# Will this change to a Trainium2 kernel pass its check?

The kernel runs 3 model parts in a row (commandr, nemotron, minicpmd) on the 8 cores of one Trainium2 chip. It is written with Tile and Bass and kept as a source tree under src/, which a build step joins into one file. The check builds it, runs it in the instruction-level simulator with the race detector on, and compares the outputs with a reference. The source before the change passes.

## The change

~~~diff
--- a/src/commandr/attention.py
+++ b/src/commandr/attention.py
@@ -13,7 +13,7 @@
         self.s, self.e = {}, {}
     def scores(self, i, heads, n):
         q, keys = self.qkv.qT, (i + 1) * P
-        s = self.k.bank(n, "scores")
+        s = self.k.bank("scores", at=n)
         for x, h in enumerate(heads):
             accumulate(self.k, s[:, x * keys : (x + 1) * keys], [(q[:, h, token_tile(i)], self.qkv.kT[:, :keys])])
         self.s[i, heads[0]] = s[:, : len(heads) * keys].rearrange("p (h k) -> p h k", h=len(heads))
@@ -44,7 +44,7 @@
         k, v = self.k, self.qkv.v
         if not hasattr(self, "mix"):
             self.mix = k.tile("mix", [P, HEADS, T])
-        o = k.bank(n, "weigh")
+        o = k.bank("weigh", at=n)
         for i in range(TT):
             accumulate(k, o[:, token_tile(i)], [(v[:, j, :], self.pT[:, h, block_of(i, j), :]) for j in range(i + 1)])
         copy = k.act.copy if h % 2 == 0 else k.dve.tensor_copy
--- a/src/commandr/mlp.py
+++ b/src/commandr/mlp.py
@@ -5,13 +5,11 @@
 class Mlp:
     def __init__(self, k, norm):
         self.k, self.norm, self.acc = k, norm, {}
-    def gate_bank(self, m):
-        return 2 + m % 2
     def project(self, kind, m, c0=0, c1=KC, alloc=True):
         group = group_of(m)
         col, per = (m - GROUPS[group][0]) * P, KC // PARTS[group]
         if alloc and c0 == 0:
-            self.acc[kind, m] = self.k.bank(self.gate_bank(m) if kind == "g" else 7, kind)
+            self.acc[kind, m] = self.k.bank(kind, i=m)
         return accumulate(
             self.k, self.acc[kind, m][:, :T],
             [(self.k.w[kind, group, c // per][:, c % per, col : col + P], self.norm.hT[c // 8][:, c % 8, :])
@@ -30,8 +28,8 @@
         self.k.dve.tensor_tensor(hid_out, self.s_s[:], u[:], op=ALU.mult)
     def hidden(self, m, hid_out, scale=False):
         k, group, norm = self.k, group_of(m), self.norm
-        gate = self.acc["g", m] = k.bank(self.gate_bank(m), "g")
-        up = self.acc["u", m] = k.bank(6 + (m + 1) % 2, "u")
+        gate = self.acc["g", m] = k.bank("g", i=m)
+        up = self.acc["u", m] = k.bank("u", i=m)
         g_s, s_s, u_s = (self.scratch(name) for name in ("g_s", "s_s", "u_s"))
         w = {kind: [k.w[kind, group, part][:] for part in range(PARTS[group])] for kind in "gu"}
         hT = [t[:] for t in norm.hT]
--- a/src/commandr/norm.py
+++ b/src/commandr/norm.py
@@ -24,14 +24,14 @@
         self.g_rows = k.tile("g_rows", [KG, D // KG])
         k.stream.rows(k.act, self.g_rows[:], k.ins["g_a"][:].rearrange("(b f) -> b f", b=KG))
     def spread_gain(self, n):
-        self.g_turned = self.k.bank(n, "gain", (P, 8, KG), BF16)
+        self.g_turned = self.k.bank("gain", (P, 8, KG), BF16, at=n)
         columns_of_rows(self.k, self.g_turned, self.g_rows, 8)
     def keep_gain(self):
         turned = self.g_turned[:].rearrange("p c b -> p b c")
         self.k.act.copy(self.g_f[:], turned)
         self.k.dve.tensor_copy(self.g[:], turned.unsqueeze(3).to_broadcast([P, KG, 8, RUN]))
     def warm_up(self, n, count, on=None):
-        keep_warm(self.k, count, self.k.bank(n, "warm")[:], on=None if on is None else on[:, :512])
+        keep_warm(self.k, count, self.k.bank("warm", at=n)[:], on=None if on is None else on[:, :512])
     def total(self, i, dve, act):
         k, xt = self.k, self.k.x[i]
         xc = self.xc[i] = k.tile(f"xc{i % 2}", [P, D])
@@ -54,7 +54,7 @@
     def centred(self, i):
         return self.xc[i][:].rearrange("t (b p c) -> t b c p", b=KG, c=8)
     def turn(self, i, b, n):
-        tp = self.tp[i, b] = self.k.bank(n, "xT", (P, 8, P), BF16)
+        tp = self.tp[i, b] = self.k.bank("xT", (P, 8, P), BF16, at=n)
         turn(self.k, [(tp[:, j, :], self.centred(i)[:, b, j, :]) for j in range(8)])
     def turn_dve(self, i, b):
         xT, xv = self.k.tile("xT", [P, 8, P]), self.centred(i)
@@ -81,7 +81,7 @@
     def split(self):
         self.spread.split(self.rstd[:])
     def broadcast(self, n):
-        bc = self.k.bank(n, "rstd_bc")
+        bc = self.k.bank("rstd_bc", at=n)
         self.spread.spread(bc[:, :T])
         self.k.dve.tensor_copy(self.rstd_bc[:], bc[:, :T])
     def take_power(self):
--- a/src/commandr/output.py
+++ b/src/commandr/output.py
@@ -12,8 +12,8 @@
         self.k, self.wino = k, wino
         self.all, self.sent = {}, {}
     def open(self):
-        self.wino.open_banks(OWN, ((0, 1), (4, 5)))
-        self.acc = self.k.bank(3, "mix2")
+        self.wino.open_banks(OWN)
+        self.acc = self.k.bank("mix2")
     def pairs(self, h, i, cols=slice(0, NO), cores=range(N_CORES)):
         return [(self.all[h][:, r, token_tile(i)], self.k.wo[h][:, r, cols]) for r in cores]
     def readers(self, h, instructions):
@@ -39,7 +39,6 @@
     def keep(self):
         self.x_mix = self.k.tile("x_mix", [P, NO], F32)
         self.k.dve.tensor_tensor(self.x_mix[:], self.acc[:], self.k.xres["xres2"][:, 0, :], op=ALU.add)
-LAST_BANKS = {2: (2, 3), 3: (6, 7), 4: (0, 1), 5: (2, 4)}
 class Down:
     def __init__(self, k, wino, mix):
         self.k, self.wino, self.mix = k, wino, mix
@@ -57,7 +56,7 @@
         return [self.wino.banks[g, i][:] for i in range(2)]
     def first_tiles_theirs(self, ready, behind):
         k, wino = self.k, self.wino
-        wino.open_banks(PARTNER, ((2, 3), (6, 7)))
+        wino.open_banks(PARTNER)
         self.common = k.tile("common_sums", [P, 3, HALF_N], F32)
         self.rest = k.tile("rest", [P, 2, 2, HALF_N], F32)
         sent = [k.tile(f"sent{g}", [P, 2, 2, HALF_N]) for g in PARTNER]
@@ -115,7 +114,7 @@
         return [(self.hid_all[m][:, r, token_tile(2)], self.k.wd[m][:, r, cols]) for m in range(FC) for r in range(DIE)]
     def last_tile_theirs(self, n):
         k, (_, first, width) = self.k, PIECES[n]
-        acc = k.bank(LAST_BANKS[n][0], f"theirs{n}")
+        acc = k.bank("theirs", i=n)
         sent, out = k.tile(f"sent{n}", [P, 1, width]), acc[:, :width]
         pairs = self.last_tile(slice(first, first + width))
         sum_and_store(k, f"their_piece{n}", [(pairs, out, lambda: k.dve.tensor_copy(sent[:, 0], out))], [acc],
@@ -124,7 +123,7 @@
     def finish(self, n, got):
         k, (_, first, width) = self.k, PIECES[n]
         rest = self.mix.x_mix[:, first : first + width]
-        acc = k.bank(LAST_BANKS[n][1], f"piece{n}")
+        acc = k.bank("piece", i=n)
         own, out = k.tile(f"fin_own{n}", [P, 1, width]), acc[:, :width]
         pairs = self.last_tile(slice(NO + first, NO + first + width))
         sum_and_store(
--- a/src/commandr/pair.py
+++ b/src/commandr/pair.py
@@ -2,7 +2,6 @@
 from src.common.base import ACT, ALU, F32, P
 from src.commandr.config import T
 HALF_T = T // 2
-PAIR_BANKS = {"g": (0, 1, 3, 4), "u": (5, 6, 2, 7)}
 PAIR_PLACES = {1: (0, 0), 6: (0, 1), 2: (1, 0), 3: (1, 1), 5: (2, 0), 4: (2, 1), 7: (3, 0)}
 class Pair:
     def __init__(self, k, norm):
@@ -29,7 +28,7 @@
         seven.form(self.k, "T", [self.weights(kind)])
     def half(self, kind, out=None):
         k, rstd = self.k, self.norm.rstd_bc
-        banks = [k.bank(b, f"pair_{kind}") for b in PAIR_BANKS[kind]]
+        banks = k.space.all_banks(f"pair_{kind}")
         product = lambda n: banks[PAIR_PLACES[n][0]][:, HALF_T * PAIR_PLACES[n][1] : HALF_T * (PAIR_PLACES[n][1] + 1)]
         scratch = k.tile("pair_scratch", [P, 4, HALF_T], F32)
         value = k.tile(f"pair_{kind}", [P, 2, 2, HALF_T], F32)
--- a/src/commandr/plan.py
+++ b/src/commandr/plan.py
@@ -1,4 +1,4 @@
-from src.common.arena import SMALL_END, family, in_kb
+from src.common.arena import SMALL_END, Plan, family, in_kb
 from src.common.base import KB
 _SMALL = 198.5
 _PLACES = {
@@ -28,4 +28,11 @@
            | family("fin", 0, 0, 38, 40.25, 42.5, 44.5) | family("fin_own", 28, 29, 182.5, 182.78125, 183.0625, 183.3125))
 PLACES = in_kb(_PLACES | _PIECES)
 SMALL = (int(_SMALL * KB) + 768, SMALL_END)
+BANKS = {
+    "q": (0, 2, 4), "kv": (1, 3, 5),
+    "g": (2, 3), "u": (7, 6), "pair_g": (0, 1, 3, 4), "pair_u": (5, 6, 2, 7),
+    "products0": (2, 3), "products1": (6, 7), "products2": (0, 1), "products3": (4, 5), "mix2": (3,),
+    "theirs": (0, 2, 2, 6), "piece": (1, 4, 3, 7),
+}
+PLAN = Plan(PLACES, SMALL, BANKS)
 
--- a/src/commandr/products.py
+++ b/src/commandr/products.py
@@ -1,7 +1,6 @@
 from src.common import seven
 from src.common.base import N_CORES, P
 from src.commandr.config import FC, NO, token_tile
-GROUPS_N = 4
 GROUP_N = NO // 2
 HALF_N = GROUP_N // 2
 PARTNER, OWN = (0, 1), (2, 3)
@@ -11,10 +10,9 @@
 class Products:
     def __init__(self, k):
         self.k, self.s, self.t, self.banks = k, {}, {}, {}
-    def open_banks(self, groups, numbers):
-        for g, pair in zip(groups, numbers):
-            for i in range(2):
-                self.banks[g, i] = self.k.bank(pair[i], f"products{g}")
+    def open_banks(self, groups):
+        for g in groups:
+            self.banks[g, 0], self.banks[g, 1] = self.k.space.all_banks(f"products{g}")
     def product(self, g, n):
         i, k = {2: (0, 0), 3: (0, 1), 1: (0, 2), 6: (0, 3), 4: (1, 0), 5: (1, 2), 7: (1, 3)}[n]
         return self.banks[g, i][:, HALF_N * k : HALF_N * (k + 1)]
--- a/src/commandr/qkv.py
+++ b/src/commandr/qkv.py
@@ -17,14 +17,14 @@
         return self.norm.hT[g][:, c, token_tile(i)]
     def project_kv(self, i, g, k=True, v=True):
         if (i, "kv") not in self.acc:
-            self.acc[i, "kv"] = self.k.bank(2 * i + 1, "kv")
+            self.acc[i, "kv"] = self.k.bank("kv", i=i)
         part = slice(0 if k else 1, 2 if v else 1)
         accumulate(self.k, self.acc[i, "kv"][:, part.start * P : part.stop * P],
                    [(self.activations(i, g, c), self.k.wkv[g][:, part, c, :]) for c in range(8)],
                    first=k and g == 0, last=v and g == KG - 1)
     def project_q(self, i, g, c0=0, c1=8):
         if (i, "q") not in self.acc:
-            self.acc[i, "q"] = self.k.bank(2 * i, "q")
+            self.acc[i, "q"] = self.k.bank("q", i=i)
         accumulate(self.k, self.acc[i, "q"][:],
                    [(self.activations(i, g, c), self.k.wq[g][c // 4][:, c % 4, :]) for c in range(c0, c1)],
                    first=g + c0 == 0, last=g == KG - 1 and c1 == 8)
@@ -55,7 +55,7 @@
             k.dve.tensor_tensor(rot[:, h0 : h0 + n, :], a[:, :n].rearrange("p h i e -> p h (i e)"),
                                 b[:, :n].rearrange("p h i e -> p h (i e)"), op=ALU.add)
     def transpose(self, i, n):
-        tp = self.k.bank(n, "rotT", (P, HEADS + 1, P), BF16)
+        tp = self.k.bank("rotT", (P, HEADS + 1, P), BF16, at=n)
         turn(self.k, [(tp[:, h, :], self.rot[i][:, h, :]) for h in (HEADS, *range(HEADS))])
         self.k.act.copy(self.kT[:, token_tile(i)], tp[:, HEADS, :])
         self.k.dve.tensor_copy(self.qT[:, :, token_tile(i)], tp[:, :HEADS, :])
--- a/src/commandr/schedule.py
+++ b/src/commandr/schedule.py
@@ -8,12 +8,12 @@
 from src.commandr.norm import Norm
 from src.commandr.output import Collect, Down, Mix
 from src.commandr.pair import Pair
-from src.commandr.plan import PLACES, SMALL
+from src.commandr.plan import PLAN
 from src.commandr.products import Products
 from src.commandr.qkv import Qkv
 class Commandr(Layer):
     def __init__(self, program, out):
-        super().__init__(program, "commandr", PLACES, SMALL, out)
+        super().__init__(program, "commandr", PLAN, out)
         self.x, self.w, self.wkv, self.wq, self.wo, self.wd, self.xres = [None] * TT, {}, {}, {}, {}, {}, {}
         self.norm = Norm(self)
         self.qkv = Qkv(self, self.norm)
@@ -54,7 +54,7 @@
         mlp.hidden(2, self.own[0][:], scale=True)
         for h, n in zip(HEAD_LIST, (0, 1, 4, 5)):
             att.weigh(h, n)
-        self.last_ex = Exchange(self, self.gathered([5, 6]), sems=(0, 0), stream="b", count_own=1)
+        self.last_ex = Exchange(self, self.gathered([5, 6]), sems=(0, 0), stream="last hidden", count_own=1)
         for h in HEAD_LIST:
             self.mix.sent[h] = self.ex.gather(2 + h, att.mix[:, h, :])
         self.ex.to_die([2 + HEADS], [self.own[0][:]])
@@ -114,7 +114,7 @@
         down.sums(2)
     def first_tiles_theirs(self):
         self.last_ex.own_sends_out()
-        self.fin = Collect(self, stream="c")
+        self.fin = Collect(self, stream="output")
         for n, sent in enumerate(self.down.first_tiles_theirs(ready=3, behind=(1, 1, 1, 1, 0, 0, 0))):
             self.fin.ex.to_partner(n, sent)
         self.fin.ex.close()
--- a/src/common/arena.py
+++ b/src/common/arena.py
@@ -1,5 +1,6 @@
 from collections import deque
 from math import prod
+from typing import NamedTuple
 from concourse import mybir
 from src.common.base import BF16, F32, KB, P
 SBUF_BYTES = 212736
@@ -17,16 +18,18 @@
     return {f"{name}{n}": at for n, at in enumerate(places)}
 def in_kb(places):
     return {name: int(kb * KB) for name, kb in places.items()}
+class Plan(NamedTuple):
+    places: dict
+    small: tuple
+    banks: dict
 class Arena:
     def __init__(self, ctx, tc):
         self.sbuf = ctx.enter_context(tc.sbuf_pool(name="arena", bufs=1))
         self.psum = ctx.enter_context(tc.psum_pool(name="banks", bufs=1))
-    def space(self, owner, places, small):
-        return Space(self, owner, places, small)
 class Space:
-    def __init__(self, arena, owner, places, small):
-        self.arena, self.owner, self.places = arena, owner, dict(places)
-        self.next, self.end = small
+    def __init__(self, arena, owner, plan):
+        self.arena, self.owner, self.places, self.banks = arena, owner, dict(plan.places), plan.banks
+        self.next, self.end = plan.small
     def tile(self, name, shape, dtype=BF16):
         size = prod(shape[1:]) * mybir.dt.size(dtype)
         if name not in self.places:
@@ -37,11 +40,14 @@
         assert at % ALIGN == 0 and at + size <= SBUF_BYTES, f"{self.owner}: {name} at {at}, {size} bytes"
         key = f"{self.owner}_{name}"
         return self.arena.sbuf.tile(list(shape), dtype, name=key, tag=key, offset=at)
-    def bank(self, n, name, shape=(P, 512), dtype=F32):
+    def bank(self, name, shape=(P, 512), dtype=F32, i=0, at=None):
+        n = self.banks[name][i % len(self.banks[name])] if at is None else at
         key = f"{self.owner}_{name}"
         return self.arena.psum.tile(list(shape), dtype, name=key, tag=f"bank{n}_{key}", offset=n * BANK_BYTES)
-    def turns(self, *banks):
-        return Turns(self, banks)
+    def all_banks(self, name):
+        return [self.bank(name, i=i) for i in range(len(self.banks[name]))]
+    def turns(self, name):
+        return Turns(self, self.banks[name])
 class Turns:
     def __init__(self, space, banks):
         self.space, self.free, self.kept = space, deque(banks), {}
@@ -51,7 +57,7 @@
             self.kept[name] = n
         else:
             self.free.append(n)
-        return self.space.bank(n, name, shape, dtype)
+        return self.space.bank(name, shape, dtype, at=n)
     def drop(self, name):
         self.free.append(self.kept.pop(name))
 
--- a/src/common/constants.py
+++ b/src/common/constants.py
@@ -1,8 +1,8 @@
-from src.common.arena import SBUF_BYTES, SMALL_END
-from src.common.base import ALU, BF16, F32, P
+from src.common.arena import SBUF_BYTES, SMALL_END, Plan, Space
+from src.common.base import ALU, F32, P
 class Constants:
     def __init__(self, arena, nc):
-        space = arena.space("shared", {}, (SMALL_END, SBUF_BYTES))
+        space = Space(arena, "shared", Plan({}, (SMALL_END, SBUF_BYTES), {}))
         self.zero = space.tile("zero", [P, 512])
         nc.vector.memset(self.zero[:], 0.0)
         self.ident = space.tile("ident", [P, P])
--- a/src/common/norms.py
+++ b/src/common/norms.py
@@ -32,7 +32,7 @@
         n = r.shape[0]
         k.pe.matmul(out, lhsT=k.c.ones[0:n, 0 : out.shape[0]], rhs=r, start=i == 0, stop=i == len(rows) - 1,
                     skip_group_check=True)
-def spread_by_diagonals(k, name, values, bank):
+def spread_by_diagonals(k, name, values, i=0):
     rows, n, tiles = values.shape
     columns = n * tiles
     parts = k.tile(f"{name}_parts", [rows, 2, columns])
@@ -40,7 +40,7 @@
     blocks = k.tile(name, [rows, 2, columns, rows])
     for i in range(2):
         diagonals(k, blocks[:, i], parts[:, i])
-    out = k.bank(bank, "spread")[:, 0 : columns * rows]
+    out = k.bank("spread", i=i)[:, 0 : columns * rows]
     spread(k, out, *(blocks[:, i].rearrange("t s i -> t (s i)") for i in range(2)))
     return out.rearrange("p (s t) -> p s t", s=n)
 class SpreadByRows:
@@ -57,7 +57,7 @@
         split(self.k.pool, values, [self.terms[:, s, :] for s in range(n)], self.k.tile("left", [rows, tiles], F32)[:])
     def rows(self, bank):
         rows, n, tiles = self.shape
-        turned = self.k.bank(bank, "rows", (n * tiles, rows), BF16)
+        turned = self.k.bank("rows", (n * tiles, rows), BF16, at=bank)
         turn(self.k, [(turned[:], self.terms[:].rearrange("p s i -> p (s i)"))])
         self.row_terms = self.k.tile("rows", [n * tiles, tiles, rows])
         for j in range(tiles):
--- a/src/common/program.py
+++ b/src/common/program.py
@@ -1,4 +1,4 @@
-from src.common.arena import Arena
+from src.common.arena import Arena, Space
 from src.common.constants import Constants
 from src.common.matmul import keep_warm
 from src.common.order import Pipeline, Section
@@ -12,13 +12,13 @@
         self.pipe = Pipeline(tc)
         self.ranks = {}
 class Layer:
-    def __init__(self, program, name, places, small, out):
+    def __init__(self, program, name, plan, out):
         self.program, self.name, self.out = program, name, out
         self.tc, self.nc, self.stream, self.c = program.tc, program.nc, program.stream, program.constants
         nc = self.nc
         self.pe, self.dve, self.act, self.pool, self.sp = nc.tensor, nc.vector, nc.scalar, nc.gpsimd, nc.sync
         self.ins = {k[len(name) + 1 :]: v for k, v in program.ins.items() if k.startswith(name + "_")}
-        self.space = program.arena.space(name, places, small)
+        self.space = Space(program.arena, name, plan)
         self.tile, self.bank = self.space.tile, self.space.bank
     def rank(self, engine):
         ranks = self.program.ranks
@@ -30,5 +30,5 @@
     def load(self, name, loads, **policy):
         self.stream.issue(f"{self.name}_{name}", loads, **policy)
     def keep_warm(self, n, bank):
-        keep_warm(self, n, self.bank(bank, "warm")[:])
+        keep_warm(self, n, self.bank("warm", at=bank)[:])
 
--- a/src/minicpmd/plan.py
+++ b/src/minicpmd/plan.py
@@ -1,4 +1,4 @@
-from src.common.arena import SMALL_END, family, in_kb, run
+from src.common.arena import SMALL_END, Plan, family, in_kb, run
 from src.common.base import KB
 _TILE = 3.125
 _KB = {
@@ -27,4 +27,6 @@
     ("row_t", 1344), ("x1_f32", 1280), ("x1_hi", 640), ("x1_lo", 640), ("hid", 1600), ("silu", 800), ("up", 800),
     ("hid_t0", 1600), ("hid_t1", 1600), ("wd_sb", 640), ("y", 640))
 SMALL = (int(198.5 * KB), SMALL_END)
+BANKS = {"tp": (0, 1, 2, 3), "st": (4, 5, 6, 7)}
+PLAN = Plan(PLACES, SMALL, BANKS)
 
--- a/src/minicpmd/schedule.py
+++ b/src/minicpmd/schedule.py
@@ -6,11 +6,11 @@
 from src.minicpmd import ffn, loads, outproj, qproj, tables
 from src.minicpmd.attention import attention
 from src.minicpmd.config import B, BL, CR, E, H, HID_TILES, KT_D, KVC, OC, XD
-from src.minicpmd.plan import PLACES, SMALL
+from src.minicpmd.plan import PLAN
 class Minicpmd(Layer):
     def __init__(self, program, out):
-        super().__init__(program, "minicpmd", PLACES, SMALL, out)
-        self.tp, self.st = self.space.turns(0, 1, 2, 3), self.space.turns(4, 5, 6, 7)
+        super().__init__(program, "minicpmd", PLAN, out)
+        self.tp, self.st = self.space.turns("tp"), self.space.turns("st")
     def open_hand_over(self):
         self.x = self.tile("x", [B + 2, XD])
         return self.x[0:B, :]
--- a/src/nemotron/attention.py
+++ b/src/nemotron/attention.py
@@ -23,7 +23,7 @@
     k.vT = k.tile("vT", [P, T])
     k.uv_v = fix_mean(k, "v", k.vT[:])
 def value_rows(k):
-    pt = k.bank(0, "v", (P, 1024), BF16)
+    pt = k.bank("v_rows", (P, 1024), BF16)
     turn(k, [(pt[0:TT, c * HEAD : (c + 1) * HEAD], k.vT[:, c * TT : (c + 1) * TT]) for c in range(2)])
     k.vr = k.tile("vr", [TT, 2, HEAD])
     for c in range(2):
@@ -42,7 +42,7 @@
         self.k.dve.tensor_tensor(self.qcs[:], self.z[:].unsqueeze(1).to_broadcast([P, 2, T]), self.k.tab[:], op=ALU.mult)
     def mask(self):
         k = self.k
-        self.s = k.bank(5 + self.g, "s")
+        self.s = k.bank("scores", i=self.g)
         mask = k.mask[:].rearrange("t i r -> t (i r)")
         accumulate(k, self.s[0:TT, 0 : 3 * TT], [(k.c.ident[0:TT, 0:TT], mask)], last=False)
     def scores(self):
@@ -66,7 +66,7 @@
         self.pd = self.tile("pd", [TT, 2, TT])
         diagonals(k, self.pd[:], self.rows.inv[:])
     def transpose(self):
-        self.pt = self.k.bank(1 + self.g, "pT")
+        self.pt = self.k.bank("pT", i=self.g)
         for i in range(3):
             sl = slice(i * TT, (i + 1) * TT)
             accumulate(self.k, self.pt[0:TT, sl], [(self.pe[:, sl], self.pd[:, min(i, 1)])], first=i == 0)
@@ -75,7 +75,7 @@
         self.k.act.copy(self.pT[:], self.pt[0:TT, 0 : 3 * TT])
     def values(self):
         k = self.k
-        self.mx = k.bank((4, 0, 1)[self.g], "mx")
+        self.mx = k.bank("mix", i=self.g)
         accumulate(k, self.mx[:, 0:T], [(k.vr[:, 0, :], self.pT[:, 0 : 2 * TT])], last=False)
         accumulate(k, self.mx[:, TT:T], [(k.vr[:, 1, :], self.pT[:, 2 * TT : 3 * TT])], first=False)
     def store(self):
--- a/src/nemotron/ffn.py
+++ b/src/nemotron/ffn.py
@@ -13,7 +13,7 @@
     return [(k.wu[m][c // 2][:, c % 2, u * P : (u + 1) * P], k.x1_all[m][:, c, :]) for c in cores]
 LAST_CORES = 6
 def start_up(k):
-    k.up_bank = [k.bank(i, "up") for i in (2, 3, 4, 0, 1)]
+    k.up_bank = k.space.all_banks("up")
     k.up = [k.up_bank[u // 2][:, 256 * (u % 2) : 256 * (u % 2) + NX] for u in range(NU)]
     for m in range(NM):
         for c in range(N_CORES if m < NM - 1 else LAST_CORES):
@@ -58,19 +58,19 @@
     s, m = divmod(o, NM)
     return k.dve.scalar_tensor_tensor(k.part[i][:, o - PIECES[i][0], :], k.x1T[:, m, tokens_of(i)], k.own[:, s : s + 1],
                                       acc, op0=ALU.mult, op1=ALU.add)
-DOWN_BANKS = (5, 6, 7, 2, 3, 4)
 def first_tiles(k):
-    tiles = range(len(DOWN_BANKS))
-    accs = [k.bank(DOWN_BANKS[o], "dn") for o in tiles]
+    accs = k.space.all_banks("down")
     for u in range(NU):
-        for o in tiles:
-            accumulate(k, accs[o][:, 0:T], down_pairs(k, o, [u]), first=u == 0, last=u == NU - 1)
-    for o in tiles:
-        store_partial(k, 0, o, accs[o][:, 0:T])
+        for o, acc in enumerate(accs):
+            accumulate(k, acc[:, 0:T], down_pairs(k, o, [u]), first=u == 0, last=u == NU - 1)
+    for o, acc in enumerate(accs):
+        store_partial(k, 0, o, acc[:, 0:T])
+    return len(accs)
 def output_tiles(k, i, outputs):
     tokens = tokens_of(i)
-    turns = [(o + 8 * (i == 3)) % len(DOWN_BANKS) for o in outputs]
-    banks = {turn: k.bank(DOWN_BANKS[turn], "dn") for turn in dict.fromkeys(turns)}
+    depth = len(k.space.banks["down"])
+    turns = [(o + 8 * (i == 3)) % depth for o in outputs]
+    banks = {turn: k.bank("down", i=turn) for turn in dict.fromkeys(turns)}
     weights = list({id(t): t[:] for o in outputs for t, _ in k.wd[o]}.values())
     def job(o, turn):
         acc = banks[turn][:, 0 : tokens.stop - tokens.start]
@@ -81,7 +81,7 @@
     k.ex.scatter(i, k.part[i][:], "R p S f -> S p R f", counted=True)
 def reduce_partials(k, i):
     n = len(PIECES[i][1])
-    red = k.bank(i % 2, "red")
+    red = k.bank("reduced", i=i)
     for r in range(N_CORES):
         for a in range(n):
             accumulate(k, red[0:TT, a * P : (a + 1) * P], [(k.part_all[i][:, r, a * TT : (a + 1) * TT], k.c.ident[:])],
--- a/src/nemotron/plan.py
+++ b/src/nemotron/plan.py
@@ -1,4 +1,4 @@
-from src.common.arena import SMALL_END, family, in_kb
+from src.common.arena import SMALL_END, Plan, family, in_kb
 from src.common.base import KB
 _KB = {
     "x": 64,
@@ -24,4 +24,11 @@
 }
 PLACES = in_kb(_KB) | {name: _ATTENTION + at for name, at in _OVER_X.items()}
 SMALL = (int(198.5 * KB), SMALL_END)
+BANKS = {
+    "gain": (5,), "tables": (4,), "hT": (5, 6, 7), "spread": (6, 7), "acc": (0, 1, 2, 3), "v": (4,),
+    "v_rows": (0,), "scores": (5, 6, 7), "pT": (1, 2, 3), "mix": (4, 0, 1), "x1": (5, 6, 7), "stats": (5,),
+    "up": (2, 3, 4, 0, 1), "down": (5, 6, 7, 2, 3, 4),
+    "reduced": (0, 1),
+}
+PLAN = Plan(PLACES, SMALL, BANKS)
 
--- a/src/nemotron/qkv.py
+++ b/src/nemotron/qkv.py
@@ -4,7 +4,7 @@
 from src.common.transposes import columns_of_rows, copy_scaled, turn_by_matmul
 from src.nemotron.config import BLOCK, EPS, HEAD, JL, NB, NX, T, TT, sender_of
 def gain_columns(k):
-    pa = k.bank(5, "gain", (P, JL, 16), BF16)
+    pa = k.bank("gain", (P, JL, 16), BF16)
     columns_of_rows(k, pa, k.rows_a, JL)
     k.ga = k.tile("ga", [P, JL, 2 * NB], F32)
     k.dve.tensor_copy(k.ga[:], pa[:, :, 0 : 2 * NB])
@@ -17,7 +17,7 @@
     return k.x[:, a, first : first + BLOCK]
 def half_block(k, i):
     b, half = divmod(i, 2)
-    pt = k.bank(5 + i % 3, "hT")
+    pt = k.bank("hT", i=i)
     for s in range(2):
         for a in range(2):
             o = s * T + a * TT
@@ -40,8 +40,8 @@
     k.dve.tensor_scalar(k.ln[:, 0, :], mv[:, :, 0], -1.0, None, op0=ALU.mult)
     k.dve.tensor_tensor(k.ln[:, 1, :], ve[:], k.ln[:, 2, :], op=ALU.mult)
 def tables(k):
-    a = spread_by_diagonals(k, "ln_d", k.ln[:, 0:2, :], 6)
-    b = spread_by_diagonals(k, "ln_e", k.ln[:, 2:3, :], 7)
+    a = spread_by_diagonals(k, "ln_d", k.ln[:, 0:2, :])
+    b = spread_by_diagonals(k, "ln_e", k.ln[:, 2:3, :], i=1)
     k.nmean, k.std, k.rstd = (k.tile(name, [P, T], F32) for name in ("ln_nmean", "ln_std", "ln_rstd"))
     k.act.copy(k.rstd[:], b[:, 0])
     k.act.copy(k.nmean[:], a[:, 0])
@@ -63,7 +63,7 @@
                    first=b == 0, last=b == NB - 1)
 def norm_and_project(k):
     k.ln_st = k.tile("ln_st", [TT, 2, NB, 6], F32)
-    k.acc = {name: k.bank(i, name) for i, name in enumerate(("k", "q0", "q1", "q2"))}
+    k.acc = dict(zip(("k", "q0", "q1", "q2"), k.space.all_banks("acc")))
     for b in range(NB):
         if b < 3:
             block_stats(k, 2 * b)
@@ -76,7 +76,7 @@
             tables(k)
         qkv_block(k, b)
 def project_v(k):
-    k.acc["v"] = k.bank(4, "v")
+    k.acc["v"] = k.bank("v")
     for b in range(NB):
         qkv_block(k, b, ("v",))
 def take_uv(k, names):
--- a/src/nemotron/schedule.py
+++ b/src/nemotron/schedule.py
@@ -4,11 +4,11 @@
 from src.common.program import Layer
 from src.nemotron import ffn, loads, qkv, tables, wo
 from src.nemotron.attention import attention
-from src.nemotron.config import BLOCK, D, NB, NM, NU, NX, PIECES, QH, T, TT
-from src.nemotron.plan import PLACES, SMALL
+from src.nemotron.config import BLOCK, NB, NM, NU, NX, QH, T, TT
+from src.nemotron.plan import PLAN
 class Nemotron(Layer):
     def __init__(self, program, out):
-        super().__init__(program, "nemotron", PLACES, SMALL, out)
+        super().__init__(program, "nemotron", PLAN, out)
         self.wk, self.wq, self.wu, self.wd = [], [], [], []
     def early_tables(self):
         self.load("gain", loads.gain_rows(self))
@@ -18,7 +18,7 @@
         tables.repeat_rope_rows(self)
     def open_hand_over(self, parts):
         self.x = self.tile("x", [TT, 2, N_CORES * BLOCK])
-        self.ex = Exchange(self, [self.x[:]], stream="d", count_own=1)
+        self.ex = Exchange(self, [self.x[:]], stream="hand-over", count_own=1)
         x = self.x[:].rearrange("t a (r p f) -> t a r p f", r=N_CORES, p=parts)
         return HandOver(self.ex, 0, [x[:, :, :, p, :] for p in range(parts)], T)
     def first_loads(self):
@@ -41,7 +41,7 @@
         self.act.preload_act_table_set(LN_EXP_TABLES)
         tables.own_tokens(self)
         qkv.gain_columns(self)
-        tables.rope_and_gain_tables(self, bank=4)
+        tables.rope_and_gain_tables(self)
         self.mix_all = [self.tile(f"mix_all{g}", [P, N_CORES, T]) for g in range(QH)]
         self.x1_all = [self.tile(f"x1_all{m}", [P, N_CORES, NX]) for m in range(NM)]
         self.st_all = self.tile("st_all", [TT, N_CORES, 4], F32)
@@ -77,8 +77,7 @@
             ffn.finish_up(self, i)
             ffn.relu2(self, i)
     def ffn_down(self):
-        ffn.first_tiles(self)
-        ffn.output_tiles(self, 0, range(len(ffn.DOWN_BANKS), 8))
+        ffn.output_tiles(self, 0, range(ffn.first_tiles(self), 8))
         ffn.exchange_partials(self, 0)
         ffn.output_tiles(self, 1, range(8, 16))
         ffn.exchange_partials(self, 1)
--- a/src/nemotron/tables.py
+++ b/src/nemotron/tables.py
@@ -32,8 +32,8 @@
     k.rope_rep = k.tile("rope_rep", [48, 4, 2, 2, ROT])
     for s in range(2):
         k.pool.tensor_copy(k.rope_rep[:, :, s], k.rope_raw[:, s].unsqueeze(2).to_broadcast([48, 4, 2, ROT]))
-def rope_and_gain_tables(k, bank):
-    pt = k.bank(bank, "tables", (P, 1024), BF16)
+def rope_and_gain_tables(k):
+    pt = k.bank("tables", (P, 1024), BF16)
     turn(k, [(pt[:, 48 * a : 48 * a + 48], k.rope_rep[:, a].rearrange("p s d i -> p (s d i)")) for a in range(4)])
     turn(k, [(pt[:, T : T + 48], k.rows_m[:])])
     cs = k.tile("rope_cs", [P, T], F32)
--- a/src/nemotron/wo.py
+++ b/src/nemotron/wo.py
@@ -6,7 +6,7 @@
 def send_mix(k, g):
     k.ex.gather(g, k.mixT[:, g, :], gate=g == QH - 1)
 def residual(k):
-    k.x1 = [k.bank(5 + m, "x1") for m in range(NM)]
+    k.x1 = k.space.all_banks("x1")
     for m in range(NM):
         for a in range(2):
             turn_by_matmul(k, k.x1[m][:, a * TT : (a + 1) * TT], k.xo[:, a, m * P : (m + 1) * P], first=a == 0, last=False)
@@ -19,7 +19,7 @@
     k.act.copy(k.x1T[:, m, :], k.x1[m][:, 0:T])
     k.act.activation(k.x1sq[:, m, :], k.x1T[:, m, :], ACT.Square)
 def send_stats(k):
-    st, first = k.bank(5, "st"), True
+    st, first = k.bank("stats"), True
     for m in range(NM):
         for a in range(2):
             for s, x in enumerate((k.x1T, k.x1sq)):
@@ -39,5 +39,5 @@
     k.dve.tensor_scalar(ve[:], ve[:], 0.0, EPS, op0=ALU.max, op1=ALU.add)
     root_by_pow(k, val[:, 1, :], ve[:])
     k.bc = k.tile("ln2_bc", [P, 2, T], F32)
-    k.act.copy(k.bc[:], spread_by_diagonals(k, "ln2_d", val[:], 6))
+    k.act.copy(k.bc[:], spread_by_diagonals(k, "ln2_d", val[:]))
 
~~~

## Review

The change moves bank numbers into a Plan. In the new spread_by_diagonals the parameter i is also the variable of a loop ahead of the bank request. The question is what the function's lines say between the loop and that request.

~~~text
$ cat -n src/common/norms.py | sed -n '1,75p'
1	from src.common.base import ACT, ALU, BF16, F32, I32
2	from src.common.constants import add_diagonal
3	from src.common.transposes import copy_scaled, diagonals, turn
4	def root_by_exp(k, out, var, scale=1.0, bias=None):
5	    how = {} if bias is None else {"bias": bias[0 : out.shape[0], :]}
6	    k.act.activation(out, var, ACT.Ln, scale=scale, **how)
7	    k.act.activation(out, out, ACT.Exp, scale=-0.5)
8	def square_sum(k, total, x, junk, **how):
9	    k.act.activation(junk, x, ACT.Square, accum_out=total, **how)
10	def newton(k, out, root, var, scratch):
11	    k.dve.tensor_tensor(scratch, root, root, op=ALU.mult)
12	    k.dve.tensor_tensor(scratch, scratch, var, op=ALU.mult)
13	    k.dve.tensor_scalar(scratch, scratch, -0.5, 1.5, op0=ALU.mult, op1=ALU.add)
14	    k.dve.tensor_tensor(out, root, scratch, op=ALU.mult)
15	def root_by_pow(k, out, var):
16	    k.pool.tensor_tensor(out, var, k.c.minus_half[0 : out.shape[0], 0 : out.shape[1]], op=ALU.pow)
17	def split(engine, x, terms, rest=None):
18	    for i, term in enumerate(terms[:-1]):
19	        engine.tensor_copy(term, x)
20	        left = terms[-1] if i == len(terms) - 2 else rest
21	        engine.tensor_tensor(left, x, term, op=ALU.subtract)
22	        x = left
23	EXPONENT, MANTISSA, ONE = 0x7F800000, 0x007FFFFF, 0x3F800000
24	def power_of_two(k, out, x, scratch):
25	    k.dve.tensor_scalar(scratch.bitcast(I32), x.bitcast(I32), EXPONENT, None, op0=ALU.bitwise_and)
26	    k.dve.tensor_copy(out, scratch)
27	def drop_power(k, x):
28	    bits = x.bitcast(I32)
29	    return k.dve.tensor_scalar(bits, bits, MANTISSA, ONE, op0=ALU.bitwise_and, op1=ALU.bitwise_or)
30	def spread(k, out, *rows):
31	    for i, r in enumerate(rows):
32	        n = r.shape[0]
33	        k.pe.matmul(out, lhsT=k.c.ones[0:n, 0 : out.shape[0]], rhs=r, start=i == 0, stop=i == len(rows) - 1,
34	                    skip_group_check=True)
35	def spread_by_diagonals(k, name, values, bank):
36	    rows, n, tiles = values.shape
37	    columns = n * tiles
38	    parts = k.tile(f"{name}_parts", [rows, 2, columns])
39	    split(k.dve, values.rearrange("t s a -> t (s a)"), [parts[:, 0], parts[:, 1]])
40	    blocks = k.tile(name, [rows, 2, columns, rows])
41	    for i in range(2):
42	        diagonals(k, blocks[:, i], parts[:, i])
43	    out = k.bank(bank, "spread")[:, 0 : columns * rows]
44	    spread(k, out, *(blocks[:, i].rearrange("t s i -> t (s i)") for i in range(2)))
45	    return out.rearrange("p (s t) -> p s t", s=n)
46	class SpreadByRows:
47	    TERMS = 3
48	    def __init__(self, k, rows, tiles):
49	        self.k, self.shape = k, (rows, self.TERMS, tiles)
50	        self.pick = k.tile("pick", [self.TERMS * tiles, tiles], F32)
51	        k.pool.memset(self.pick[:], 0.0)
52	        for s in range(self.TERMS):
53	            add_diagonal(k.nc, self.pick[:], tiles * s)
54	    def split(self, values):
55	        rows, n, tiles = self.shape
56	        self.terms = self.k.tile("terms", [rows, n, tiles])
57	        split(self.k.pool, values, [self.terms[:, s, :] for s in range(n)], self.k.tile("left", [rows, tiles], F32)[:])
58	    def rows(self, bank):
59	        rows, n, tiles = self.shape
60	        turned = self.k.bank(bank, "rows", (n * tiles, rows), BF16)
61	        turn(self.k, [(turned[:], self.terms[:].rearrange("p s i -> p (s i)"))])
62	        self.row_terms = self.k.tile("rows", [n * tiles, tiles, rows])
63	        for j in range(tiles):
64	            copy_scaled(self.k, self.row_terms[:, j, :], turned[:], self.pick[:, j : j + 1])
65	    def spread(self, out):
66	        spread(self.k, out, self.row_terms[:].rearrange("q i t -> q (i t)"))
~~~

Lines 41 to 43 show it: the loop leaves i at 1, so with (6, 7) under "spread" in BANKS the changed line 43 yields bank 7 for any caller. Hazards named: H1, both calls in tables() share bank 7 and lose the bank 6 slot; H2, the bank of "u" in project. Who reads a and b in qkv.py, in which order?

~~~text
$ cat -n src/nemotron/qkv.py | sed -n '1,80p'
1	from src.common.base import ALU, BF16, F32, P
2	from src.common.matmul import accumulate
3	from src.common.norms import root_by_pow, spread_by_diagonals
4	from src.common.transposes import columns_of_rows, copy_scaled, turn_by_matmul
5	from src.nemotron.config import BLOCK, EPS, HEAD, JL, NB, NX, T, TT, sender_of
6	def gain_columns(k):
7	    pa = k.bank(5, "gain", (P, JL, 16), BF16)
8	    columns_of_rows(k, pa, k.rows_a, JL)
9	    k.ga = k.tile("ga", [P, JL, 2 * NB], F32)
10	    k.dve.tensor_copy(k.ga[:], pa[:, :, 0 : 2 * NB])
11	    k.hT = k.tile("hT", [P, NB, JL, NX])
12	    for s in range(2):
13	        k.dve.tensor_copy(k.hT[:, :, :, T + s].rearrange("p b j -> p j b"), k.ga[:, :, s * NB : (s + 1) * NB])
14	BY_DVE = (5, 8, 11)
15	def block_of_x(k, b, a):
16	    first = sender_of(b) * BLOCK
17	    return k.x[:, a, first : first + BLOCK]
18	def half_block(k, i):
19	    b, half = divmod(i, 2)
20	    pt = k.bank(5 + i % 3, "hT")
21	    for s in range(2):
22	        for a in range(2):
23	            o = s * T + a * TT
24	            turn_by_matmul(k, pt[:, o : o + TT], block_of_x(k, b, a)[:, 2 * half + s :: JL], first=s == 0 and a == 0)
25	    for s in range(2):
26	        j, src = 2 * half + s, pt[:, s * T : (s + 1) * T]
27	        g = k.ga[:, j, b : b + 1]
28	        copy_scaled(k, k.hT[:, b, j, 0:T], src, g, on_act=i not in BY_DVE)
29	def block_stats(k, b):
30	    for a in range(2):
31	        k.dve.bn_stats(k.ln_st[:, a, b, :], block_of_x(k, b, a))
32	def stats(k):
33	    mv = k.tile("ln_mv", [TT, 2, 2], F32)
34	    for a in range(2):
35	        k.dve.bn_aggr(mv[:, a, :], k.ln_st[:, a].rearrange("p c s -> p (c s)"))
36	    k.ln = k.tile("ln_val", [TT, 3, 2], F32)
37	    ve = k.tile("ln_ve", [TT, 2], F32)
38	    k.dve.tensor_scalar(ve[:], mv[:, :, 1], EPS, None, op0=ALU.add)
39	    root_by_pow(k, k.ln[:, 2, :], ve[:])
40	    k.dve.tensor_scalar(k.ln[:, 0, :], mv[:, :, 0], -1.0, None, op0=ALU.mult)
41	    k.dve.tensor_tensor(k.ln[:, 1, :], ve[:], k.ln[:, 2, :], op=ALU.mult)
42	def tables(k):
43	    a = spread_by_diagonals(k, "ln_d", k.ln[:, 0:2, :], 6)
44	    b = spread_by_diagonals(k, "ln_e", k.ln[:, 2:3, :], 7)
45	    k.nmean, k.std, k.rstd = (k.tile(name, [P, T], F32) for name in ("ln_nmean", "ln_std", "ln_rstd"))
46	    k.act.copy(k.rstd[:], b[:, 0])
47	    k.act.copy(k.nmean[:], a[:, 0])
48	    k.act.copy(k.std[:], a[:, 1])
49	    k.tab = k.tile("rope_tab", [P, 2, T], F32)
50	    k.kcos, k.ksin = (k.tile(name, [64, T], F32) for name in ("kcos", "ksin"))
51	    k.pool.tensor_tensor(k.kcos[:], k.kcos_f[:], k.rstd[0:64, :], op=ALU.mult)
52	    k.pool.tensor_tensor(k.ksin[:], k.ksin_f[:], k.rstd[0:64, :], op=ALU.mult)
53	def scale_query_table(k):
54	    k.dve.tensor_tensor(k.tab[:], k.tab_f[:], k.rstd[:].unsqueeze(1).to_broadcast([P, 2, T]), op=ALU.mult)
55	def qkv_block(k, b, names=("k", "q0", "q1", "q2")):
56	    for name in names:
57	        if name[0] == "q":
58	            g = int(name[1])
59	            w = k.wq[b][:, :, g * HEAD : (g + 1) * HEAD]
60	        else:
61	            w = k.wk[b][:] if name == "k" else k.wv[b]
62	        accumulate(k, k.acc[name][:, 0:NX], [(w[:, j, :], k.hT[:, b, j, :]) for j in range(JL)],
63	                   first=b == 0, last=b == NB - 1)
64	def norm_and_project(k):
65	    k.ln_st = k.tile("ln_st", [TT, 2, NB, 6], F32)
66	    k.acc = {name: k.bank(i, name) for i, name in enumerate(("k", "q0", "q1", "q2"))}
67	    for b in range(NB):
68	        if b < 3:
69	            block_stats(k, 2 * b)
70	            block_stats(k, 2 * b + 1)
71	        for i in range(4 * b, min(4 * b + 4, 2 * NB)):
72	            half_block(k, i)
73	        if b == 2:
74	            stats(k)
75	        if b == NB - 1:
76	            tables(k)
77	        qkv_block(k, b)
78	def project_v(k):
79	    k.acc["v"] = k.bank(4, "v")
80	    for b in range(NB):
~~~

Lines 43 to 48 show it: b is requested at line 44, and b is copied by act at line 46 before a is copied at lines 47 and 48. For H1, the tag and slot decide whether b waits for a. What tag, offset and pool does the bank method use?

~~~text
$ cat -n src/common/arena.py | sed -n '1,60p'
1	from collections import deque
2	from math import prod
3	from concourse import mybir
4	from src.common.base import BF16, F32, KB, P
5	SBUF_BYTES = 212736
6	SHARED_BYTES = 1600
7	SMALL_END = SBUF_BYTES - SHARED_BYTES
8	BANK_BYTES = 2 * KB
9	ALIGN = 32
10	def run(first, *tiles):
11	    places = {}
12	    for name, size in tiles:
13	        places[name] = first
14	        first += -(-size // ALIGN) * ALIGN
15	    return places
16	def family(name, *places):
17	    return {f"{name}{n}": at for n, at in enumerate(places)}
18	def in_kb(places):
19	    return {name: int(kb * KB) for name, kb in places.items()}
20	class Arena:
21	    def __init__(self, ctx, tc):
22	        self.sbuf = ctx.enter_context(tc.sbuf_pool(name="arena", bufs=1))
23	        self.psum = ctx.enter_context(tc.psum_pool(name="banks", bufs=1))
24	    def space(self, owner, places, small):
25	        return Space(self, owner, places, small)
26	class Space:
27	    def __init__(self, arena, owner, places, small):
28	        self.arena, self.owner, self.places = arena, owner, dict(places)
29	        self.next, self.end = small
30	    def tile(self, name, shape, dtype=BF16):
31	        size = prod(shape[1:]) * mybir.dt.size(dtype)
32	        if name not in self.places:
33	            self.places[name] = self.next
34	            self.next += -(-size // ALIGN) * ALIGN
35	            assert self.next <= self.end, f"{self.owner}: no room for {name}: {self.next} > {self.end}"
36	        at = self.places[name]
37	        assert at % ALIGN == 0 and at + size <= SBUF_BYTES, f"{self.owner}: {name} at {at}, {size} bytes"
38	        key = f"{self.owner}_{name}"
39	        return self.arena.sbuf.tile(list(shape), dtype, name=key, tag=key, offset=at)
40	    def bank(self, n, name, shape=(P, 512), dtype=F32):
41	        key = f"{self.owner}_{name}"
42	        return self.arena.psum.tile(list(shape), dtype, name=key, tag=f"bank{n}_{key}", offset=n * BANK_BYTES)
43	    def turns(self, *banks):
44	        return Turns(self, banks)
45	class Turns:
46	    def __init__(self, space, banks):
47	        self.space, self.free, self.kept = space, deque(banks), {}
48	    def tile(self, name, shape, dtype=F32, keep=False):
49	        n = self.free.popleft()
50	        if keep:
51	            self.kept[name] = n
52	        else:
53	            self.free.append(n)
54	        return self.space.bank(n, name, shape, dtype)
55	    def drop(self, name):
56	        self.free.append(self.kept.pop(name))
~~~

arena.py lines 40 to 42 showed a tag per bank and owner name and an offset per bank. Still open for H1: what becomes of a bufs=1 slot asked for again. Where do the pages in docs discuss it?

~~~text
$ grep -rnE 'bufs=1|deadlock|slot|same tag|offset=|released' docs
(library or docs, not printed)
~~~

The docs grep pointed to 02-tile.md line 29 for tile offsets. For H1, what does that page say of tiles at an offset whose bytes are asked for again while an earlier tile has readers to come?

~~~text
$ cat -n docs/trainium-docs/programming-models/02-tile.md | sed -n '20,99p'
(library or docs, not printed)
~~~

For H1, at which lines does the Tile page treat reads of a tile whose memory was given out again?

~~~text
$ grep -rnE 'offset|[Rr]elease|cycle|[Dd]eadlock|stale|overwrit' docs/trainium-docs/programming-models/02-tile.md
(library or docs, not printed)
~~~

The page answered: in 02-tile.md line 48 a tile's first write waits for the last use of tiles written earlier on its bytes, and lines 61, 62 and 206 concern bank offsets and cycles, the last under a written order. For H1, does src fix the engine order: where are manual_schedule, priorities or Section used?

~~~text
$ grep -rnE 'manual_schedule|priority|Section\(|Pipeline|tc\.|tile_critical|add_manual_dep' src
src/main.py:16:        ctx.enter_context(tc.manual_schedule())
src/common/arena.py:22:        self.sbuf = ctx.enter_context(tc.sbuf_pool(name="arena", bufs=1))
src/common/arena.py:23:        self.psum = ctx.enter_context(tc.psum_pool(name="banks", bufs=1))
src/common/stream.py:11:        self.tc, self.nc = tc, tc.nc
src/common/stream.py:12:        self.ring = [tc.alloc_semaphore(f"stream{n}") for n in range(self.RING)]
src/common/stream.py:13:        self.gate = tc.alloc_semaphore("stream_gate")
src/common/stream.py:23:        with self.tc.tile_critical(name=name, done=done):
src/common/order.py:1:class Pipeline:
src/common/order.py:3:        self.sems = [tc.alloc_semaphore(f"pipe_{e}") for e in ("pe", "dve", "act")]
src/common/order.py:19:        self.guard = k.tc.tile_critical(name=f"{k.name}_{name}", done=self.done)
src/common/order.py:30:        k.tc.declare_no_dep(i.ins, send.ins, reason=reason)
src/common/exchange.py:14:        self.cc = self.stack.enter_context(self.tc.collective(
src/common/exchange.py:59:        for arm in self.tc.SwitchCoreId([ET.Pool]):
src/common/exchange.py:79:        for arm in self.tc.SwitchCoreId([ET.Pool]):
src/common/exchange.py:86:        for arm in self.tc.SwitchCoreId([ET.Pool, ET.SP]):
src/common/program.py:4:from src.common.order import Pipeline, Section
src/common/program.py:8:        self.tc, self.nc, self.ins, self.outs = tc, tc.nc, ins, outs
src/common/program.py:10:        self.constants = Constants(self.arena, tc.nc)
src/common/program.py:12:        self.pipe = Pipeline(tc)
src/common/program.py:29:        return Section(self, name)
~~~

The grep of the page pointed to 02-tile.md line 206 for a written order that cannot run. The question for H1 is what the lines around it say: in which mode does the program order bind an engine, and is the old slot's release needed there?

~~~text
$ cat -n docs/trainium-docs/programming-models/02-tile.md | sed -n '190,269p'
(library or docs, not printed)
~~~

Line 206 of 02-tile.md asks for a written order that can run, and names the case of an instruction whose pool slot nothing frees but one written after it on its own engine; main.py line 16 enters a manual schedule. Still open for H1: which engines a call without arguments lists. The page on Tile has an example at line 194 that names two engines. Which lines of the page describe the argument engines or its absence?

~~~text
$ grep -rnE manual_schedule docs/trainium-docs/programming-models/02-tile.md
(library or docs, not printed)
~~~

Line 184 of 02-tile.md says each engine keeps the written order when no engines are named. The grep of src listed main.py line 16 as the place of manual_schedule. For H1 the region must contain the layer that calls tables(). What does main.py run inside it?

~~~text
$ cat -n src/main.py | sed -n '1,60p'
1	from contextlib import ExitStack
2	from src.common.program import Program
3	from src.commandr.config import input_shard_spec as spec_commandr
4	from src.commandr.schedule import Commandr
5	from src.minicpmd.config import input_shard_spec as spec_minicpmd
6	from src.minicpmd.schedule import Minicpmd
7	from src.nemotron.config import input_shard_spec as spec_nemotron
8	from src.nemotron.schedule import Nemotron
9	from src.schedule import run
10	def input_shard_spec():
11	    layers = (("commandr", spec_commandr), ("nemotron", spec_nemotron), ("minicpmd", spec_minicpmd))
12	    return {f"{name}_{k}": v for name, spec in layers for k, v in spec().items()}
13	def tile_stack_commandr_nemotron_minicpmd_kernel(tc, ins, outs):
14	    with ExitStack() as ctx:
15	        program = Program(ctx, tc, ins, outs)
16	        ctx.enter_context(tc.manual_schedule())
17	        run(Commandr(program, outs[0]), Nemotron(program, outs[1]), Minicpmd(program, outs[2]))
~~~

main.py 16 and 17 enclose every layer. For H1 and H2, the complete list of spread_by_diagonals callers and of project's callers is needed. Which lines of src call them, and with which kind and m is project called?

~~~text
$ grep -rnE 'spread_by_diagonals|\.project\(|\.hidden\(|gate_bank' src
src/nemotron/attention.py:94:    h[0].project()
src/nemotron/attention.py:99:    h[1].project()
src/nemotron/attention.py:105:    h[2].project()
src/nemotron/wo.py:3:from src.common.norms import root_by_pow, spread_by_diagonals
src/nemotron/wo.py:42:    k.act.copy(k.bc[:], spread_by_diagonals(k, "ln2_d", val[:], 6))
src/nemotron/qkv.py:3:from src.common.norms import root_by_pow, spread_by_diagonals
src/nemotron/qkv.py:43:    a = spread_by_diagonals(k, "ln_d", k.ln[:, 0:2, :], 6)
src/nemotron/qkv.py:44:    b = spread_by_diagonals(k, "ln_e", k.ln[:, 2:3, :], 7)
src/schedule.py:24:    n.hidden()
src/commandr/schedule.py:33:        self.load("hidden_BC", [x for group in "BC" for kind in "gu" for x in loads.hidden(self, kind, group)])
src/commandr/schedule.py:34:        mlp.project("g", 0, 0, 20)
src/commandr/schedule.py:37:        mlp.project("g", 0, 20, 28)
src/commandr/schedule.py:43:        mlp.project("g", 0, 28, 32)
src/commandr/schedule.py:46:        mlp.project("u", 0)
src/commandr/schedule.py:52:        self.ex.to_die([1], [self.hidden(1)])
src/commandr/schedule.py:54:        mlp.hidden(2, self.own[0][:], scale=True)
src/commandr/schedule.py:76:        self.mlp.hidden(m, self.own[m][:])
src/commandr/schedule.py:81:        self.ex.to_die([HEADS + 3], [self.hidden(3)])
src/commandr/schedule.py:83:        self.ex.to_die([HEADS + 4], [self.hidden(4)])
src/commandr/mlp.py:8:    def gate_bank(self, m):
src/commandr/mlp.py:14:            self.acc[kind, m] = self.k.bank(self.gate_bank(m) if kind == "g" else 7, kind)
src/commandr/mlp.py:33:        gate = self.acc["g", m] = k.bank(self.gate_bank(m), "g")
src/commandr/mlp.py:46:                    last = self.project(kind, m, 8 * b, 8 * b + 8, alloc=False)
src/commandr/front.py:13:    c.load("front", front + loads.rope(c) + loads.hidden(c, "g", "A"))
src/commandr/front.py:78:    c.load("up_A", loads.hidden(c, "u", "A"))
src/commandr/front.py:85:    qkv.project(2, 0)
src/commandr/front.py:89:    qkv.project(2, 1)
src/commandr/front.py:107:    qkv.project(2, 3)
src/common/norms.py:35:def spread_by_diagonals(k, name, values, bank):
~~~

Project asks for "u" at m=0, so bank 7 stands and H2 closes. H1 stands. How does the check end for the changed kernel?

## Verdict

1. The change moves bank numbers into Plan.banks and gives spread_by_diagonals a parameter i=0. Its loop "for i in range(2)" (norms.py 41-42) ends with i at 1, so the changed line 43 takes entry 1 of (6, 7), bank 7, for any caller.
2. Before, qkv.py 43 put a in bank 6 and line 44 put b in bank 7, so neither needed the other's bank.
3. Now both tiles have the same tag and offset in a bufs=1 pool (arena.py 23, 42). By the Tile page, line 48, b's first write waits for a's last use.
4. a's last uses are the act copies at qkv.py 47 and 48. The act copy at 46 reads b. main.py 16 orders every engine as written, so 46 goes first: b's matmul (norms.py 33) waits for 47 and 48, these stand behind 46, and 46 waits for b. The Tile page, line 206, asks for a written order that can run; the case it names lies on one engine, while this cycle spans pe and act.
5. The "u" bank: project asks for it at m=0 (commandr/schedule.py 46), bank 7 as before; closed. Risk that weighs most: step 4.

Forecast: deadlock.

## The check

~~~text
tile_stack_commandr_nemotron_minicpmd.py: 49 modules, 2789 lines
E   concourse.bass_interp.DeadlockException: Deadlock detected!
E   Tile nemotron_wd2_2_16600 (needed by I-26241, InstRemoteWaitInc from src/common/stream.py:23) is waiting for a slot of tag 'nemotron_wd2_2' (without tag= or offset=, a tile's tag is its name) of pool 'arena' (bufs=1); live tiles on the bytes of that tag's free slots: nemotron_wq5_7990.
E   Tile nemotron_spread_16391 (needed by I-16392, InstMatmult from src/common/norms.py:33) is waiting for a slot of tag 'bank7_nemotron_spread' of pool 'banks' (bufs=1); all of that tag's slots are held by nemotron_spread_16382.
E   If the tiles on a line above must be live at the same time, raise bufs= for their tag or give some of them another tag.
E   If tiles on the same bytes must be live at the same time, give one of them other bytes, for example with offset= or a larger ring window.
Core 0 deadlocked waiting for tile slot nemotron_wd2_2_16600 (space=SB, bytes=786432, tag=Some("nemotron_wd2_2_arena_95")) in I-26241
Core 0 deadlocked waiting for tile slot nemotron_spread_16391 (space=PSUM, bytes=262144, tag=Some("bank7_nemotron_spread_banks_98")) in I-16392
(cores stuck: [0]; every core's waits and its program are in check.log)
1 failed
~~~

## Finding the cause

The check answered that the kernel ends in a deadlock at the build, with nemotron_spread_16391 waiting for the bank 7 slot that nemotron_spread_16382 holds, which is H1. The other wait, wd2_2 behind wq5, likely follows from it. Does a loop variable other than i restore banks 6 and 7 and let the build finish?

The message names tile nemotron_spread_16391, needed by the matmul at norms.py 33, waiting for the slot of tag bank7_nemotron_spread, held by nemotron_spread_16382. The change gave spread_by_diagonals a parameter i, but the loop "for i in range(2)" at line 41 overwrites it with 1 before line 43 asks for the bank, so a and b in qkv.py 43 and 44 both get bank 7. The act copies of a at qkv.py 47 and 48 stand behind the copy of b at line 46 in the written order (main.py 16), and b's matmul waits for those copies: a cycle. The wd2_2 line likely follows from it: at b=NB-1=5, qkv_block, which reads k.wq[5], comes after tables() (qkv.py 75 to 77), so wq5 stays live.

~~~diff
--- a/src/common/norms.py
+++ b/src/common/norms.py
@@ -38,8 +38,8 @@
     parts = k.tile(f"{name}_parts", [rows, 2, columns])
     split(k.dve, values.rearrange("t s a -> t (s a)"), [parts[:, 0], parts[:, 1]])
     blocks = k.tile(name, [rows, 2, columns, rows])
-    for i in range(2):
-        diagonals(k, blocks[:, i], parts[:, i])
+    for term in range(2):
+        diagonals(k, blocks[:, term], parts[:, term])
     out = k.bank("spread", i=i)[:, 0 : columns * rows]
     spread(k, out, *(blocks[:, i].rearrange("t s i -> t (s i)") for i in range(2)))
     return out.rearrange("p (s t) -> p s t", s=n)
~~~

With i no longer overwritten, a is placed in bank 6, b in bank 7 and ln2 in bank 6, as in the source before the change. The build likely finds no cycle, the wd2_2 wait likely goes with it, and the check likely passes.

~~~text
tile_stack_commandr_nemotron_minicpmd.py: 49 modules, 2789 lines
Relative error of output 0 in the simulator: 5.560e-03
Relative error of output 1 in the simulator: 8.346e-03
Relative error of output 2 in the simulator: 8.626e-03
1 passed
~~~

## Why

In src/common/norms.py the change gave spread_by_diagonals a parameter i, which the function's own loop left at 1, so each "spread" tile took bank 7. In tables() of src/nemotron/qkv.py, b's first matmul then waited for a's slot, while the written order put act's copy of b ahead of its two copies of a, the last uses of a. The build stopped with nemotron_spread_16391 waiting for the slot held by nemotron_spread_16382. Renaming the loop variable alone made the check pass; the wd2_2 wait went too. That patch also returned the ln2 tile to bank 6, so the runs do not isolate the pair in tables(). To carry away: with b copied before a, the kernel passed with a in bank 6 and b in bank 7, and its build deadlocked with both in bank 7.

Read before the verdict: src/common/norms.py:1-75, src/nemotron/qkv.py:1-80, src/common/arena.py:1-60, docs/trainium-docs/programming-models/02-tile.md:20-99, docs/trainium-docs/programming-models/02-tile.md:190-269, src/main.py:1-60.
